# Will this change to a Trainium2 kernel pass its check?

The kernel runs 3 model parts in a row (gemma, jetmoe, whisper) on the 8 cores of one Trainium2 chip. It is written with Tile and Bass and kept as a source tree under src/, which a build step joins into one file. The check builds it, runs it in the instruction-level simulator with the race detector on, and compares the outputs with a reference. The source before the change passes.

## The change

~~~diff
--- a/src/common/sync.py
+++ b/src/common/sync.py
@@ -50,4 +50,7 @@
         if queue:
             instruction.then_inc(queue[0], 1)
         self.owed = queue[1:]
+    def settle(self, issue):
+        while self.owed:
+            self(issue())
 
--- a/src/jetmoe/body.py
+++ b/src/jetmoe/body.py
@@ -5,15 +5,15 @@
 from src.common.sync import section, shift_code
 from src.jetmoe.combine import finish_sums, hand_on, send_rows, start_sums
 from src.jetmoe.config import (
-    AHEAD, BATCHES, COMPLETE, DOWN, E, HALVES, HIDDEN, LAST, N_GROUPS, N_PIECES, SEND_BEHIND, SENDS, SHARED_AT, TB,
+    AHEAD, BATCHES, COMPLETE, DOWN, E, HALVES, HIDDEN, LAST, N_GROUPS, N_PIECES, SEND_BEHIND, SENDS, SHARED_AT, SUMS_AT, TB,
 )
 from src.jetmoe.dispatch import (
     evacuate_gathered, evacuate_half, evacuate_tile, gather_tile, norm_scales, slot_scales_prepare, sum_squares,
     transpose_tile,
 )
-from src.jetmoe.down import copy_rows, cut_windows, down_pieces, turn_windows
+from src.jetmoe.down import add_nothing, copy_rows, cut_windows, down_pieces, turn_windows
 from src.jetmoe.overflow import recompute_dense
-from src.jetmoe.plan import DOWN_BANKS, LATE
+from src.jetmoe.plan import CUT_BANKS, DOWN_BANKS, LAST_BANKS, LATE, TURN_BANKS
 from src.jetmoe.route import load_slots_in_use, load_window_starts
 from src.jetmoe.routed import activate_gate, gate_projection, multiply_up, up_projection
 from src.jetmoe.shared import (
@@ -34,7 +34,7 @@
         "transpose:1 gather:1 half:1:0:act half:1:1:dve squares:1 preload:silu",
         "products:0",
         """norms:0:2 products:1 activate:0 activate:1 resume squares:2 transpose:2 gather:2 take:2 norms:2:3 turn:0
-        products:2 turn:1 activate:2""",
+        products:2 activate:2 turn:1""",
     )
     play(k, order[step], STAGES)
     if step == TB - 1:
@@ -80,28 +80,41 @@
         done(p.sent, TB, k.s_send, k.hs_all, k.wsd, *(shared_down_bank(k, b) for b in range(2)))
         summing = [k.bank[b] for b, (first, _) in enumerate(DOWN_BANKS) if first < DOWN[0][3]]
         done(p.summed, TB, k.hid, *summing, *k.ring.read())
-def down_section(k, p):
-    with section(k.tc, "down") as done:
-        for i, groups in enumerate(BATCHES):
-            done(p.rows[groups[-1]], 2, k.y_send[i])
-        done(p.rows[N_GROUPS - 1], 2, k.yw, k.c.ident, k.hid, *k.bank)
-        last = [i for i in k.ring.last_pieces() if i >= 2 * N_PIECES + SHARED_AT]
-        for n, i in enumerate(last):
-            done(p.spent, n + 1, k.ring.slots[i % k.ring.n])
-        p.down.spent = p.spent
-        down_pieces(k, p, range(SHARED_AT, COMPLETE[0] + 2))
+def take_pieces(k, p, done, first, end):
+    last = [n for n in range(first, end) if not k.ring.has_later(2 * N_PIECES + n)]
+    for count, n in enumerate(last):
+        done(p.spent, count + 1, k.ring.slots[(2 * N_PIECES + n) % k.ring.n])
+    down_pieces(k, p, range(first, end))
+    return p.spent, len(last)
+def cut_and_copy(k, p, groups):
+    for which in (DVE, ACT):
+        for g in groups:
+            cut_windows(k, p, g, which)
+        for g in groups:
+            copy_rows(k, p, g, which)
+def rows_section(k, p):
+    with section(k.tc, "rows") as done:
+        take_pieces(k, p, done, SHARED_AT, COMPLETE[0] + 2)
         turn_windows(k, p, 0)
         turn_windows(k, p, 1)
-        down_pieces(k, p, range(COMPLETE[0] + 2, len(DOWN)))
-        turn_windows(k, p, 2)
-        turn_windows(k, p, 3)
-        for which in (DVE, ACT):
-            for groups in ((0, 1), (2, 3)):
-                for g in groups:
-                    cut_windows(k, p, g, which)
-                for g in groups:
-                    copy_rows(k, p, g, which)
+        cut_and_copy(k, p, [g for i in AHEAD for g in BATCHES[i]])
+        for i in AHEAD:
+            done(p.rows[BATCHES[i][-1]], 2, k.y_send[i])
+        done(p.rows[BATCHES[AHEAD[-1]][-1]], 2, k.yw, k.c.ident, k.hid, *k.bank)
         k.nc.gpsimd.wait_ge(k.ring.freed, SEND_BEHIND)
+def pieces_section(k, p, first, end):
+    with section(k.tc, f"pieces{first}") as done:
+        reached = take_pieces(k, p, done, first, end)
+        p.settle(lambda: add_nothing(k))
+        done(*reached, k.hid, *(k.bank[b] for b in LAST_BANKS))
+def last_section(k, p):
+    with section(k.tc, "last") as done:
+        take_pieces(k, p, done, SUMS_AT, len(DOWN))
+        for g in BATCHES[LAST]:
+            turn_windows(k, p, g)
+        cut_and_copy(k, p, BATCHES[LAST])
+        used = {b for g in BATCHES[LAST] for b in (*CUT_BANKS[g].values(), *TURN_BANKS[g])}
+        done(p.rows[N_GROUPS - 1], 2, k.yw, k.c.ident, k.hid, k.y_send[LAST], *(k.bank[b] for b in sorted(used)))
 def routed_expert(k):
     p = k.p
     gate_up_section(k, p)
@@ -121,19 +134,25 @@
     with k.tc.If(flag > 0):
         recompute_dense(k)
 def down_and_sums(k, between):
+    p = k.p
     shared_rows_exchange(k)
     k.ex_hidden.settle()
-    down_section(k, k.p)
-    k.free(*(f"slot{i}" for i in range(k.ring.n)))
-    k.finished_tiles()
+    p.down.spent = p.spent
+    rows_section(k, p)
+    k.own_tiles()
     k.rows = {i: send_rows(k, i) for i in AHEAD}
-    k.ex_root = open_exchange(k, k.finished, len(BATCHES), 0, "c")
     for i in AHEAD:
         for g in BATCHES[i]:
             start_sums(k, g)
+    pieces_section(k, p, COMPLETE[0] + 2, SUMS_AT)
+    for i in AHEAD:
         finish_batch(k, i)
         hand_on(k, i)
     k.handed = k.copied
+    last_section(k, p)
+    k.free(*(f"slot{i}" for i in range(k.ring.n)))
+    k.finished_tiles()
+    k.ex_root = open_exchange(k, k.finished, len(BATCHES), 0, "c")
     between()
     for g in BATCHES[LAST]:
         start_sums(k, g)
--- a/src/jetmoe/config.py
+++ b/src/jetmoe/config.py
@@ -29,6 +29,7 @@
 IN_SBUF = (2, 4, 6)
 DOWN = [(r, 2, 0, 10) for r in range(0, 22, 2)] + [(r, min(5, 22 - r), 10, 6) for r in range(0, 22, 5)]
 COMPLETE = (10, 10, 15, 15)
+SUMS_AT = 14
 SEND_BEHIND = 2 * N_PIECES + COMPLETE[0] + 1
 FSJ = FSL // 16
 HALVES = ((0, 6), (6, FSJ))
--- a/src/jetmoe/down.py
+++ b/src/jetmoe/down.py
@@ -3,7 +3,7 @@
 from src.common.products import take
 from src.common.ring import Sums
 from src.jetmoe.config import CAP, COMPLETE, DOWN, GROUPS, NF, N_GROUPS, PER_BANK, STRIDE, WIN, in_batch
-from src.jetmoe.plan import CUT_BANKS, DOWN_BANKS, TURN_BANKS
+from src.jetmoe.plan import CUT_BANKS, DOWN_BANKS, LAST_BANKS, TURN_BANKS
 from src.jetmoe.routed import slots_matmul
 def down_sums(k):
     return Sums(k.bank, DOWN_BANKS, CAP, STRIDE)
@@ -27,6 +27,9 @@
             w, start, last = piece[:, ts(a * cols + c, P)], fb == 0 and sums.opens(blk), fb == NF - 1
             mm = slots_matmul(k, sums[blk], w, k.hid[:, fb, :], fb == 0, start=start, stop=last)
             p.down.took(n, mm, *([ends[blk]] if last and blk in ends else ()))
+def add_nothing(k):
+    place = k.bank[LAST_BANKS[0]][:, PER_BANK * STRIDE : PER_BANK * STRIDE + 1]
+    return k.nc.tensor.matmul(place, k.c.zeros[:, 0:P], k.c.zero_columns(1), start=False, stop=False, skip_group_check=True)
 def cut_windows(k, p, g, which):
     if which not in CUT_BANKS[g]:
         return
--- a/src/jetmoe/layer.py
+++ b/src/jetmoe/layer.py
@@ -40,10 +40,11 @@
         self.hs_last = tile("last", "hs_last", [P, TURNS, 2, 16])
         self.sg_last = tile("last", "sg_last", [P, FSL], F32)
         self.s_send = tile("s_send", "s_send", [P, TB, DSL])
-    def finished_tiles(self):
+    def own_tiles(self):
         self.own = [
             self.tile("own_last" if i == LAST else "own", f"own{i}", [OWN, batch_width(i)]) for i in range(len(BATCHES))
         ]
+    def finished_tiles(self):
         self.near, self.far = [], []
         for i, in_sbuf in enumerate(IN_SBUF):
             n, rows = batch_width(i), T - in_sbuf * OWN
--- a/src/jetmoe/plan.py
+++ b/src/jetmoe/plan.py
@@ -46,6 +46,7 @@
 CUT_BANKS = ({DVE: 0, ACT: 1}, {DVE: 2, ACT: 3}, {DVE: 4}, {ACT: 5})
 TURN_BANKS = ((6, 7), (0, 1), (2, 3), (4, 5))
 SUM_BANKS = ({DVE: 2, ACT: 3}, {DVE: 6, ACT: 7}, {ACT: 0}, {ACT: 1})
+LAST_BANKS = (4, 5)
 LATE_BANKS = (0, 1)
 LATE, KEPT = ("own", "small", "y_recv_last", "y_send_last"), ("near", "next", "own_last")
 
--- a/src/schedule.py
+++ b/src/schedule.py
@@ -44,14 +44,14 @@
     jetmoe_body.routed_expert(moe)
     text = Whisper(program, program.outs[2], moe.following[0:TEXT_TOKENS, :])
     with program.tc.manual_schedule():
-        jetmoe_body.down_and_sums(moe, lambda: whisper_body.first_stages(text))
+        jetmoe_body.down_and_sums(moe, lambda: (whisper_body.first_stages(text), store_rows(gemma)))
         gemma.map.close()
         moe.map.let_go(*(bank for bank in range(N_BANKS) if bank not in LATE_BANKS))
         moe.free(*(region for region in moe.map.regions if region not in (*LATE, *KEPT)))
         whisper_body.token_path(
             text, moe.handed, lambda: jetmoe_body.finish_last(moe),
             [lambda: collect(moe, AHEAD), lambda: collect(moe, (LAST,))],
-            [lambda: (store_rows(gemma), store_moe(moe, AHEAD)), lambda: store_moe(moe, (LAST,))],
+            [lambda: store_moe(moe, AHEAD), lambda: store_moe(moe, (LAST,))],
         )
 def feed(moe, slots, pieces=None, **how):
     moe.slots(*slots)
~~~

## Review

The diff splits down_section in src/jetmoe/body.py into rows_section, pieces_section and last_section, and moves finish_batch and hand_on between them. This look follows from those hunks: which waits, semaphores and orders did the old down_section and down_and_sums set, and in what order did they release banks and slots?

~~~text
$ cat -n src/jetmoe/body.py | sed -n '48,127p'
48	def connect_hidden(k):
49	    k.hidden_tiles()
50	    landings = [tile for _, _, landing in k.beside for tile in landing]
51	    sends = len(HALVES) * len(HIDDEN) + len(k.beside)
52	    k.ex_hidden = open_exchange(k, [k.hs_all, *landings], sends, 1, "b", patient=False)
53	def connect(k, following):
54	    k.received_tiles(following)
55	    remote = [k.s_recv, *k.y_recv, k.following]
56	    k.ex = open_exchange(k, remote, SENDS, 1, "a", patient=False)
57	def shared_expert(k):
58	    play(k, "load_slots", STAGES)
59	def gate_up_section(k, p):
60	    nc = k.nc
61	    with section(k.tc, "gate_up") as done:
62	        k.shape_reg = nc.tensor.shape_register(0)
63	        nc.tensor.move_shape([k.shape_reg], [[(1, k.n_slots)]])
64	        shared_activate(k, TB - 1, p)
65	        gate_projection(k, p)
66	        activate_gate(k, p)
67	        up_projection(k, p)
68	        multiply_up(k, p)
69	        used = [k.hsT[-1], k.hs_last, k.sg_last, k.rstd, k.c.ident, k.rs_wide, k.pick, k.slot_rstd]
70	        done(p.tile3, 4, *used, k.hid, *k.bank, *k.ring.read())
71	        done(p.upped, N_BANKS, k.sg, k.hT)
72	def down_start_section(k, p):
73	    with section(k.tc, "down_start") as done:
74	        p.down = Reader(k.ring, k.nc.tensor, p, 2 * N_PIECES, len(DOWN), P)
75	        down_pieces(k, p, range(SHARED_AT))
76	        k.nc.tensor.wait_ge(p.upped, N_BANKS)
77	        for b in range(TB):
78	            shared_down_products(k, p, b)
79	        take_shared_rows(k, p)
80	        done(p.sent, TB, k.s_send, k.hs_all, k.wsd, *(shared_down_bank(k, b) for b in range(2)))
81	        summing = [k.bank[b] for b, (first, _) in enumerate(DOWN_BANKS) if first < DOWN[0][3]]
82	        done(p.summed, TB, k.hid, *summing, *k.ring.read())
83	def down_section(k, p):
84	    with section(k.tc, "down") as done:
85	        for i, groups in enumerate(BATCHES):
86	            done(p.rows[groups[-1]], 2, k.y_send[i])
87	        done(p.rows[N_GROUPS - 1], 2, k.yw, k.c.ident, k.hid, *k.bank)
88	        last = [i for i in k.ring.last_pieces() if i >= 2 * N_PIECES + SHARED_AT]
89	        for n, i in enumerate(last):
90	            done(p.spent, n + 1, k.ring.slots[i % k.ring.n])
91	        p.down.spent = p.spent
92	        down_pieces(k, p, range(SHARED_AT, COMPLETE[0] + 2))
93	        turn_windows(k, p, 0)
94	        turn_windows(k, p, 1)
95	        down_pieces(k, p, range(COMPLETE[0] + 2, len(DOWN)))
96	        turn_windows(k, p, 2)
97	        turn_windows(k, p, 3)
98	        for which in (DVE, ACT):
99	            for groups in ((0, 1), (2, 3)):
100	                for g in groups:
101	                    cut_windows(k, p, g, which)
102	                for g in groups:
103	                    copy_rows(k, p, g, which)
104	        k.nc.gpsimd.wait_ge(k.ring.freed, SEND_BEHIND)
105	def routed_expert(k):
106	    p = k.p
107	    gate_up_section(k, p)
108	    with k.tc.manual_schedule():
109	        k.hidden += shared_gather_send(k, 2)
110	        k.ex_hidden.to_root(k.beside, everyone=True)
111	        load_window_starts(k)
112	        written = {DVE: k.hid, ACT: k.sg, POOL: k.rstd}
113	        shift_code(k.nc, {which: (n, written[which]) for which, n in LEAP.items()})
114	    for arrival in k.hidden:
115	        k.ex_hidden.arrive(arrival)
116	    down_start_section(k, p)
117	    k.free("hs_all")
118	    k.row_tiles()
119	def overflow_check(k):
120	    flag = k.nc.values_load(k.flag[:], min_val=0, max_val=N_CORES * E + E)
121	    with k.tc.If(flag > 0):
122	        recompute_dense(k)
123	def down_and_sums(k, between):
124	    shared_rows_exchange(k)
125	    k.ex_hidden.settle()
126	    down_section(k, k.p)
127	    k.free(*(f"slot{i}" for i in range(k.ring.n)))
~~~

The lines showed one old section announcing k.y_send, k.yw, k.hid and the banks by p.rows and ring slots by p.spent. The diff adds settle in src/common/sync.py and uses done with p.spent in src/jetmoe/body.py. From these hunks: how do section, done and the semaphore classes turn a count into a wait, and what does owed hold?

~~~text
$ cat -n src/common/sync.py | sed -n '1,70p'
1	from contextlib import contextmanager
2	from concourse import mybir
3	from src.common.hw import SP, engine
4	class Semaphores:
5	    def __init__(self, tc):
6	        self.tc, self.held = tc, {}
7	    def get(self, name):
8	        if name not in self.held:
9	            self.held[name] = self.tc.alloc_semaphore(name)
10	        return self.held[name]
11	    def ring(self, name, n):
12	        return [self.get(f"{name}{i}") for i in range(n)]
13	    def engines(self, *names):
14	        return [self.get(f"by_{name}") for name in names]
15	@contextmanager
16	def section(tc, name, after=None):
17	    listed = {}
18	    def done(sem, value, *tiles):
19	        listed.setdefault((sem, value), []).extend(tile[:] for tile in tiles)
20	    with tc.tile_critical(name=name, done=listed) as inner:
21	        if after is not None:
22	            start_after(tc, inner, after)
23	        yield done
24	def start_after(tc, instruction, earlier, reason="(no reason given)"):
25	    info = mybir.DependencyInfo(mybir.DependencyClass.Sync, mybir.DependencyReason.DATA)
26	    tc.add_manual_dep(instruction, earlier.ins.name, info, reason=reason)
27	def no_wait(tc, later, earlier, reason):
28	    tc.declare_no_dep(later.ins, earlier.ins, reason=reason)
29	def shift_code(nc, nops):
30	    for which, (n, tile) in nops.items():
31	        waiter = engine(nc, which)
32	        for _ in range(n):
33	            waiter.keepalive_nop([waiter.lower_ap(tile[:])])
34	def look_back(nc, *spent, on=SP):
35	    waiter = engine(nc, on)
36	    waiter.keepalive_nop([waiter.lower_ap(tile[:]) for tile in spent])
37	def in_turn(completed, jobs, first=0):
38	    for n, (on, issue, sem) in enumerate(jobs):
39	        on.wait_ge(completed, first + n + 1)
40	        issue().then_inc(sem, 1)
41	class Signals:
42	    def __init__(self, sems, *names, **rings):
43	        self.owed = []
44	        for name in names:
45	            setattr(self, name, sems.get(name))
46	        for name, n in rings.items():
47	            setattr(self, name, sems.ring(name, n))
48	    def __call__(self, instruction, *sems):
49	        queue = [*self.owed, *sems]
50	        if queue:
51	            instruction.then_inc(queue[0], 1)
52	        self.owed = queue[1:]
~~~

The lines showed that a Signals call puts one increment on an instruction and keeps the rest in owed for later calls, while section passes its (semaphore, value) table to tile_critical. The diff replaces k.ring.last_pieces by k.ring.has_later and sets spent on p.down, a Reader. In src/common/ring.py: does has_later exist, and on which instruction does spent get its increment?

~~~text
$ cat -n src/common/ring.py | sed -n '1,80p'
1	from math import prod
2	from typing import NamedTuple
3	from src.common.hw import ts
4	from src.common.sync import section
5	class Piece(NamedTuple):
6	    src: object
7	    shape: tuple
8	class Ring:
9	    def __init__(self, program, n, pieces):
10	        self.tc, self.nc, sems = program.tc, program.nc, program.sems
11	        self.fed, self.freed, self.issued = sems.ring("fed", n), sems.get("freed"), sems.get("issued")
12	        self.n, self.pieces, self.slots = n, list(pieces), {}
13	        self.parts = [1] * len(self.pieces)
14	        self.used = {}
15	    def feed(self, name, numbers, after=None, parts=1):
16	        sync = self.nc.sync
17	        with section(self.tc, name, after) as done:
18	            done(self.issued, 1, *(self.slots[slot] for slot in sorted({i % self.n for i in numbers})))
19	            sync.sem_inc(self.issued, 1)
20	            for i in numbers:
21	                if i >= self.n:
22	                    sync.wait_ge(self.freed, i - self.n + 1)
23	                src, shape = self.pieces[i]
24	                dst, self.parts[i], width = self._place(i, shape), parts, shape[-1] // parts
25	                for n in range(parts):
26	                    at = (slice(None),) * len(shape) + (ts(n, width),)
27	                    sync.dma_start(out=dst[at], in_=src[at]).then_inc(self.fed[i % self.n], 16)
28	    def _place(self, i, shape):
29	        dst = self.slots[i % self.n][:, 0 : prod(shape)]
30	        return dst.rearrange("p (a d) -> p a d", a=shape[0]) if len(shape) == 2 else dst
31	    def wait(self, engine, i):
32	        engine.wait_ge(self.fed[i % self.n], 16 * sum(self.parts[i % self.n : i + 1 : self.n]))
33	    def piece(self, i):
34	        self.used[i % self.n] = self.slots[i % self.n]
35	        return self.slots[i % self.n]
36	    def read(self):
37	        used, self.used = list(self.used.values()), {}
38	        return used
39	    def has_later(self, i):
40	        return i + self.n < len(self.pieces)
41	    def last_pieces(self):
42	        return [i for i in range(len(self.pieces)) if not self.has_later(i)]
43	class Sums:
44	    def __init__(self, banks, spans, width, stride):
45	        self.banks, self.spans, self.width, self.stride = banks, spans, width, stride
46	    def find(self, n):
47	        return next((b, n - first) for b, (first, count) in enumerate(self.spans) if first <= n < first + count)
48	    def opens(self, n):
49	        return self.find(n)[1] == 0
50	    def completes(self, n):
51	        b, place = self.find(n)
52	        return place == self.spans[b][1] - 1
53	    def __getitem__(self, n):
54	        b, place = self.find(n)
55	        return self.banks[b][:, place * self.stride : place * self.stride + self.width]
56	    def all_of(self, b):
57	        columns = self.banks[b][:, 0 : self.spans[b][1] * self.stride]
58	        return columns.rearrange("p (a s) -> p a s", s=self.stride)[:, :, 0 : self.width]
59	def spans(count, per_bank):
60	    return [(first, min(per_bank, count - first)) for first in range(0, count, per_bank)]
61	class Reader:
62	    def __init__(self, ring, engine, signal, first, pieces, block, spent=None):
63	        self.ring, self.engine, self.signal, self.first, self.spent = ring, engine, signal, first, spent
64	        self.left = [prod(ring.pieces[first + n].shape) // block for n in range(pieces)]
65	        self.waited = 0
66	    def piece(self, n):
67	        while self.waited <= n:
68	            self.ring.wait(self.engine, self.first + self.waited)
69	            self.waited += 1
70	        return self.ring.piece(self.first + n)
71	    def took(self, n, instruction, *sems):
72	        self.left[n] -= 1
73	        if self.left[n] == 0:
74	            sems = [*sems, self.ring.freed]
75	            if self.spent is not None and not self.ring.has_later(self.first + n):
76	                sems.append(self.spent)
77	        self.signal(instruction, *sems)
~~~

The lines showed has_later exists at lines 39-40, and took appends freed when a piece's last block is issued, then spent if the piece has no later one (has_later), so spent can be delayed in owed. From the down.py hunks: which sums do the last matmuls before each section border end, which banks do cut_windows, turn_windows and copy_rows use, and what column does add_nothing write?

~~~text
$ cat -n src/jetmoe/down.py | sed -n '1,75p'
1	import concourse.bass as bass
2	from src.common.hw import ACT, BF16, DVE, N_CORES, P, engine, ts
3	from src.common.products import take
4	from src.common.ring import Sums
5	from src.jetmoe.config import CAP, COMPLETE, DOWN, GROUPS, NF, N_GROUPS, PER_BANK, STRIDE, WIN, in_batch
6	from src.jetmoe.plan import CUT_BANKS, DOWN_BANKS, TURN_BANKS
7	from src.jetmoe.routed import slots_matmul
8	def down_sums(k):
9	    return Sums(k.bank, DOWN_BANKS, CAP, STRIDE)
10	def down_order(n):
11	    _, rows, col, cols = DOWN[n]
12	    groups = [GROUPS[g] for g in range(N_GROUPS) if COMPLETE[g] == n]
13	    spans = [range(first - col, first - col + count) for first, count in groups] or [range(cols)]
14	    return [(a, c) for span in spans for a in range(rows) for c in span]
15	def down_pieces(k, p, pieces):
16	    seen, sums = 0, down_sums(k)
17	    for n in pieces:
18	        row, _, col, cols = DOWN[n]
19	        piece = p.down.piece(n)
20	        ends = {sum(GROUPS[g]) - 1: p.full[g] for g in range(N_GROUPS) if COMPLETE[g] == n}
21	        for a, c in down_order(n):
22	            fb, blk = row + a, col + c
23	            need = max(sums.find(blk)[0], fb // PER_BANK) + 1
24	            if n <= COMPLETE[0] and need > seen:
25	                k.nc.tensor.wait_ge(p.upped, need)
26	                seen = need
27	            w, start, last = piece[:, ts(a * cols + c, P)], fb == 0 and sums.opens(blk), fb == NF - 1
28	            mm = slots_matmul(k, sums[blk], w, k.hid[:, fb, :], fb == 0, start=start, stop=last)
29	            p.down.took(n, mm, *([ends[blk]] if last and blk in ends else ()))
30	def cut_windows(k, p, g, which):
31	    if which not in CUT_BANKS[g]:
32	        return
33	    b, sums = CUT_BANKS[g][which], down_sums(k)
34	    at, n = DOWN_BANKS[b]
35	    engine(k.nc, which).wait_ge(p.full[g], 1)
36	    for c in range(N_CORES):
37	        src = sums.all_of(b)[:, :, bass.ds(k.start_of[c], WIN)].rearrange("p a (u r) -> p a u r", u=2)
38	        last = take(k.nc, which, k.yw[:, at : at + n, :, c, :], src)
39	    last.then_inc(p.cut[g], 1)
40	def turn_windows(k, p, g):
41	    nc = k.nc
42	    first, n = GROUPS[g]
43	    nc.tensor.wait_ge(p.cut[g], len(CUT_BANKS[g]))
44	    if g and TURN_BANKS[g] == TURN_BANKS[g - 1]:
45	        nc.tensor.wait_ge(p.rows[g - 1], 2)
46	    for u, b in enumerate(TURN_BANKS[g]):
47	        tb = k.bank[b][:].bitcast(BF16)
48	        for a in range(n):
49	            mm = nc.tensor.transpose(tb[:, ts(a, P)], k.yw[:, first + a, u].rearrange("p s r -> p (s r)"), k.c.ident[:])
50	            p(mm, *[p.turned[g]] * (a == n - 1))
51	def copy_rows(k, p, g, which):
52	    _, n = GROUPS[g]
53	    u = (DVE, ACT).index(which)
54	    engine(k.nc, which).wait_ge(p.turned[g], u + 1)
55	    i, at = in_batch(g)
56	    src, dst = k.bank[TURN_BANKS[g][u]][:].bitcast(BF16)[:, 0 : n * P], k.y_send[i][:, u, at : at + n * P]
57	    take(k.nc, which, dst, src).then_inc(p.rows[g], 1)
~~~

The ring question was answered: has_later exists at lines 39-40 of src/common/ring.py and spent follows freed. From the diff's plan.py and config.py hunks: where are DOWN_BANKS, STRIDE, PER_BANK, BATCHES, AHEAD, SUM_BANKS, N_PIECES, SHARED_AT and their kin defined and used across src?

~~~text
$ grep -rnE '\b(DOWN_BANKS|STRIDE|PER_BANK|BATCHES|AHEAD|SUM_BANKS|SHARED_AT|N_PIECES|CAP|GROUPS|NF|zero_columns|N_SLOTS|SPAN) *=|def zero_columns|Ring\(|\bzeros =|SUM_BANKS\[' src
src/jetmoe/config.py:8:NF = F // P
src/jetmoe/config.py:14:CAP = 168
src/jetmoe/config.py:16:STRIDE = 170
src/jetmoe/config.py:17:PER_BANK = 3
src/jetmoe/config.py:20:N_PIECES = ND * F // PIECE
src/jetmoe/config.py:23:SHARED_AT = 6
src/jetmoe/config.py:25:GROUPS = ((0, 6), (6, 4), (10, 3), (13, 3))
src/jetmoe/config.py:27:BATCHES = ((0,), (1,), (2, 3))
src/jetmoe/layer.py:17:        self.ring = Ring(program, RING, weight_pieces(self.ins))
src/jetmoe/plan.py:45:DOWN_BANKS = ((0, 3), (3, 3), (6, 2), (8, 2), (10, 3), (13, 3))
src/jetmoe/plan.py:48:SUM_BANKS = ({DVE: 2, ACT: 3}, {DVE: 6, ACT: 7}, {ACT: 0}, {ACT: 1})
src/jetmoe/combine.py:10:    width, (_, at) = GROUPS[g][1] * P // len(SUM_BANKS[g]), in_batch(g)
src/jetmoe/combine.py:11:    for n, (which, b) in enumerate(SUM_BANKS[g].items()):
src/whisper/config.py:7:NF = 6
src/gemma/config.py:15:CAP = 50.0
src/common/constants.py:24:    def zero_columns(self, n):
~~~

The lines showed bank 4 and 5 sums use columns below 510 (three blocks at stride 170), and add_nothing writes column 510. Hazards: add_nothing on unwritten PSUM; p.spent counts restarting in three sections; k.own placed before ring slots are freed; sums sharing banks 2 and 3 with turns; k.ex_root opened later. From plan.py: where do own, near and the slots lie?

~~~text
$ cat -n src/jetmoe/plan.py | sed -n '1,60p'
1	from src.common.arena import SLOT, area
2	from src.common.hw import ACT, DVE
3	REGIONS = dict(
4	    gates=area("A", 4416, 160),
5	    small=area("H1", 0, 2 * SLOT),
6	    ws=area("D2", 4608, 11264),
7	    hT=area("D0 D1", 20992, 5376),
8	    last=area("C", 2 * SLOT, 1088),
9	    more=area("H2", 4096, 640),
10	    xT=area("D0 D1", 26368, 8192),
11	    hsT=area("F", 13824, 4608),
12	    hsT_last=area("D0 D1", 34560, 1536),
13	    s_send=area("D2", 2 * SLOT, 2048),
14	    hs_all=area("F", 0, 11264),
15	    next=area("F", 11264, 2560),
16	    s_recv=area("H2", 0, 4096),
17	    y_recv=area("A B", 0, 5120),
18	    y_recv_last=area("A B", 5120, 3072),
19	    near=area("E", 0, 8704),
20	    own=area("H2", 19520, 2560),
21	    own_last=area("H2", 22720, 1536),
22	    sg=area("H2", 4736, 14784),
23	    hid=area("D0 D1", 26368, 7392),
24	    yw=area("D2", SLOT, SLOT),
25	    y_send=area("F G", 13920, 5120),
26	    y_send_last=area("F G", 24576, 3072),
27	    slot0=area("H1", 2 * SLOT, SLOT),
28	    slot1=area("C", 0, SLOT),
29	    slot2=area("C", SLOT, SLOT),
30	    slot3=area("D0", 0, SLOT),
31	    slot4=area("D3", 0, SLOT),
32	    slot5=area("D3", SLOT, SLOT),
33	    slot6=area("H0", 0, SLOT),
34	    slot7=area("H0", SLOT, SLOT),
35	    slot8=area("H0", 2 * SLOT, SLOT),
36	    slot9=area("D2", 0, SLOT),
37	    slot10=area("D2", SLOT, SLOT),
38	    slot11=area("E", 0, SLOT),
39	    slot12=area("D0", SLOT, SLOT),
40	    slot13=area("G", 0, SLOT),
41	    dense=area("C"),
42	    dense_w=area("H1", 2 * SLOT, SLOT),
43	)
44	BANKS = dict(route=6, weigh=7)
45	DOWN_BANKS = ((0, 3), (3, 3), (6, 2), (8, 2), (10, 3), (13, 3))
46	CUT_BANKS = ({DVE: 0, ACT: 1}, {DVE: 2, ACT: 3}, {DVE: 4}, {ACT: 5})
47	TURN_BANKS = ((6, 7), (0, 1), (2, 3), (4, 5))
48	SUM_BANKS = ({DVE: 2, ACT: 3}, {DVE: 6, ACT: 7}, {ACT: 0}, {ACT: 1})
49	LATE_BANKS = (0, 1)
50	LATE, KEPT = ("own", "small", "y_recv_last", "y_send_last"), ("near", "next", "own_last")
~~~

The plan lines put own in H2 from byte 19520 and own_last in H2 from 22720, apart from every slot area on lines 27-40, while near shares area E with slot11 at byte 0. The diff calls finish_batch and hand_on before open_exchange sets k.ex_root. From src/jetmoe/combine.py: do start_sums, finish_sums or hand_on use k.ex_root, k.near or k.finished?

~~~text
$ cat -n src/jetmoe/combine.py | sed -n '1,75p'
1	from src.common.exchange import hand_over
2	from src.common.hw import P, SP, ts
3	from src.common.products import accumulate, take
4	from src.common.topology import arms
5	from src.jetmoe.config import GROUPS, IN_SBUF, OWN, TB, batch_columns, in_batch
6	from src.jetmoe.plan import SUM_BANKS
7	def send_rows(k, i):
8	    return k.ex.scatter_rows(k.y_recv[i][:], k.y_send[i][:], later=True)
9	def sum_places(k, g):
10	    width, (_, at) = GROUPS[g][1] * P // len(SUM_BANKS[g]), in_batch(g)
11	    for n, (which, b) in enumerate(SUM_BANKS[g].items()):
12	        yield slice(at + n * width, at + (n + 1) * width), k.bank[b][0:OWN, 0:width], which
13	def own_rows(k, cols):
14	    return [(k.pick_own[:], k.x_own[:, cols])]
15	def own_terms(k, cols):
16	    return [*own_rows(k, cols), (k.c.ident[0:OWN, 0:OWN], k.s_recv[:, cols])]
17	def start_sums(k, g, terms_of=own_terms):
18	    at = batch_columns(in_batch(g)[0]).start
19	    for cols, ob, _ in sum_places(k, g):
20	        terms = terms_of(k, slice(at + cols.start, at + cols.stop))
21	        accumulate(k.nc, ob, terms, stop=False, skip_group_check=True)
22	def finish_sums(k, g):
23	    i = in_batch(g)[0]
24	    for cols, ob, _ in sum_places(k, g):
25	        pairs = [(k.weigh[:, u, :], k.y_recv[i][:, u, cols]) for u in range(2)]
26	        accumulate(k.nc, ob, pairs, start=False, skip_group_check=True)
27	    for cols, ob, which in sum_places(k, g):
28	        k.copied = take(k.nc, which, k.own[i][:, cols], ob)
29	def collect(k, batches):
30	    def part(i, own, near, far):
31	        def slot(rank):
32	            if rank < IN_SBUF[i]:
33	                return near[ts(rank % 2, OWN), rank // 2, :]
34	            return far[ts(rank - IN_SBUF[i], OWN), :]
35	        return slot, own[:], [near[:]] + ([far[:, :]] if far is not None else [])
36	    parts = [part(i, k.own[i], k.near[i], k.far[i]) for i in batches]
37	    return k.ex_root.sends_to_root(parts, everyone=True)
38	def hand_on(k, i):
39	    cols, width = batch_columns(i), k.following.shape[1]
40	    if cols.start < width:
41	        n = min(cols.stop, width) - cols.start
42	        hand_over(k.ex, k.following, k.own[i][0:OWN:TB, 0:n], slice(cols.start, cols.start + n))
43	def store(k, batches):
44	    for core in arms(k.tc, [SP]):
45	        for i, near, far in [(i, k.near[i], k.far[i]) for i in batches] if core.rank == 0 else ():
46	            out, first = k.out[:, batch_columns(i)].rearrange("(b q) f -> b q f", b=TB), IN_SBUF[i] * OWN // TB
47	            for b in range(TB):
48	                k.stream.store((out[b, 0:first].rearrange("(a q) f -> q a f", q=P // TB), near[b::TB]))
49	            if far is not None:
50	                k.stream.store((out[:, first:], far[:, :].rearrange("(q b) f -> b q f", b=TB)))
~~~

From the section calls in src/common/sync.py line 20: tile_critical takes a done table of semaphore values. Open hazard: take_pieces restarts its p.spent count in three sections. Where in lib/concourse does tile_critical define done, and does it rebase or clear the semaphore at the section's start or end?

~~~text
$ grep -rnE 'tile_critical|done *: *|sem_base|baseline|rebase|done_values|\bdone\b.*(sem|value)' lib/concourse
(library or docs, not printed)
~~~

The combine lines showed that finish_sums uses k.own and hand_on k.ex and k.own, that start_sums, finish_sums and hand_on use neither k.ex_root nor k.near, and that collect there uses both and store uses k.near. The grep pointed to lib/concourse/tile_rust.pyi lines 849-854 for tile_critical. Open hazard from take_pieces: are the done values relative to the section's start, and what may a later section's increments do to an earlier wait?

~~~text
$ cat -n lib/concourse/tile_rust.pyi | sed -n '847,926p'
(library or docs, not printed)
~~~

Those lines of lib/concourse/tile_rust.pyi gave only a signature, so the question on relative counts stayed unanswered. Among the open hazards from the diff are the restarted p.spent counts in take_pieces and add_nothing's accumulation into column 510. In docs: what is said of done tables and semaphores shared between sections, and of start=False on a PSUM bank?

~~~text
$ grep -rnE 'done=|done table|semaphore.{0,60}(section|tile_critical)|(section|tile_critical).{0,80}semaphore|start=(True|False)|start flag|skip_group_check' docs
(library or docs, not printed)
~~~

The docs grep answered the p.spent question: docs/trainium-docs/programming-models/02-tile.md line 147 counts done values from the section's entry; memories/02-psum.md lines 14 and 129 have a start clear the bits of its whole bank, on the quadrants that its matmul writes, so that the next matmul with start=False onto bytes not written since overwrites them. From the body.py hunk: what do finish_batch and the rest of down_and_sums wait for, and does anything before open_exchange use k.ex_root or k.finished?

~~~text
$ cat -n src/jetmoe/body.py | sed -n '123,175p'
123	def down_and_sums(k, between):
124	    shared_rows_exchange(k)
125	    k.ex_hidden.settle()
126	    down_section(k, k.p)
127	    k.free(*(f"slot{i}" for i in range(k.ring.n)))
128	    k.finished_tiles()
129	    k.rows = {i: send_rows(k, i) for i in AHEAD}
130	    k.ex_root = open_exchange(k, k.finished, len(BATCHES), 0, "c")
131	    for i in AHEAD:
132	        for g in BATCHES[i]:
133	            start_sums(k, g)
134	        finish_batch(k, i)
135	        hand_on(k, i)
136	    k.handed = k.copied
137	    between()
138	    for g in BATCHES[LAST]:
139	        start_sums(k, g)
140	    k.rows[LAST] = send_rows(k, LAST)
141	    k.ex_root.meet(*k.finished)
142	    k.ex.settle()
143	    overflow_check(k)
144	def finish_batch(k, i):
145	    k.ex.arrive(k.rows[i])
146	    for g in BATCHES[i]:
147	        finish_sums(k, g)
148	def finish_last(k):
149	    finish_batch(k, LAST)
150	    k.map.let_go()
151	    k.free(*LATE)
~~~

From add_nothing, own_tiles and store_rows in the diff: which lines define the constants' zeros and zero_columns, the bank tiles, the ring length RING, AHEAD and finished, and where do zeros and store_rows serve elsewhere in src, so that operand types, widths, lifetimes and the new store position can be judged?

~~~text
$ grep -rnE 'zeros\b|zero_columns|store_rows|RING\b|finished\b|\bAHEAD\b.*=|LAST\b.*= |\.bank = |bank\(|psum.*512|def row_tiles|SLOT *=|def collect' src
src/jetmoe/dispatch.py:16:def half_bank(k, h):
src/jetmoe/dispatch.py:20:    transpose_all(k.nc, k.c.ident[:], [(half_bank(k, j // 8)[:, j % 8, :], x[:, j, :]) for j in range(ND)])
src/jetmoe/dispatch.py:26:    take_blocks(k.nc, which, k.xT[b % 2][:, js, :], half_bank(k, h), k.gT[:, js], wide=which == DVE)
src/jetmoe/body.py:80:        done(p.sent, TB, k.s_send, k.hs_all, k.wsd, *(shared_down_bank(k, b) for b in range(2)))
src/jetmoe/body.py:130:    k.ex_root = open_exchange(k, k.finished, len(BATCHES), 0, "c")
src/jetmoe/body.py:140:    k.rows[LAST] = send_rows(k, LAST)
src/jetmoe/body.py:141:    k.ex_root.meet(*k.finished)
src/jetmoe/config.py:22:RING = 14
src/jetmoe/config.py:28:AHEAD, LAST = (0, 1), 2
src/jetmoe/layer.py:6:    BATCHES, CAP, D, DSL, FSJ, FSL, HIDDEN, IN_SBUF, LAST, ND, NF, N_GROUPS, OWN, PIECE, RING, T, TB, TURNS, batch_width,
src/jetmoe/layer.py:17:        self.ring = Ring(program, RING, weight_pieces(self.ins))
src/jetmoe/layer.py:25:        self.bank = self.map.hold(range(N_BANKS), [P, 512])
src/jetmoe/layer.py:52:        self.finished = [*self.near, *(far[:, :] for far in self.far if far is not None)]
src/jetmoe/layer.py:57:    def row_tiles(self):
src/jetmoe/route.py:36:    ps = k.psum("route", [P, 512])
src/jetmoe/shared.py:4:def shared_bank(k, b):
src/jetmoe/shared.py:7:    out = shared_bank(k, b)[:, 0 : 2 * FSL].rearrange("p (n f) -> p n f", n=2)
src/jetmoe/shared.py:10:    nc, bank = k.nc, shared_bank(k, b)
src/jetmoe/shared.py:51:def shared_down_bank(k, b):
src/jetmoe/shared.py:54:    return shared_down_bank(k, b)[:, ts(b // 2, DSL)]
src/jetmoe/combine.py:29:def collect(k, batches):
src/whisper/cross_attn.py:11:    s = k.psum("cross_scores", [120, 3, 512], turn=j)
src/whisper/body.py:122:def token_path(k, finished, finish, collects, stores):
src/whisper/body.py:123:    first_loads(k, finished)
src/whisper/cross_kv.py:26:        cell["ps"] = k.psum(bank(), [P, P])
src/whisper/cross_kv.py:37:        ps = k.psum(bank(), [P, P])
src/whisper/cross_kv.py:56:        cell["ps"] = k.psum(bank(), [P, 320])
src/whisper/cross_kv.py:66:    def bank():
src/whisper/vectors.py:21:    with k.nc.allow_low_precision("sums of one 1 and zeros"):
src/whisper/vectors.py:53:        ps = k.psum(bank(), [P, 3])
src/whisper/vectors.py:61:        k.lnB, out = feature_columns(k, "tokens", k.rowsB, "lnB", bank(), BF16, NK)
src/whisper/vectors.py:64:        ps = k.psum(bank(), [80, 2, 7])
src/whisper/vectors.py:71:        ps = spread(k, k.b_cv[:], bank())
src/schedule.py:5:from src.gemma.down import keep_own, sent_rows, store as store_rows
src/schedule.py:54:            [lambda: (store_rows(gemma), store_moe(moe, AHEAD)), lambda: store_moe(moe, (LAST,))],
src/gemma/body.py:42:    k.c.make_zeros()
src/common/products.py:54:        k.nc.tensor.matmul(out, k.c.zeros[:, 0:P], k.c.zero_columns(2 * ZEROS), start=True, stop=True)
src/common/arena.py:5:SLOT = 8192
src/common/arena.py:44:    def bank(self, bank, shape, dtype, name):
src/common/arena.py:68:        tiles = [self.arena.bank(bank, shape, dtype, f"{self.layer}_held") for bank in banks]
(51 lines in all)
~~~

The last lines showed RING = 14, banks of 512 columns, k.c.zeros and zero_columns used likewise at src/common/products.py:54, and lines 144-147 without k.ex_root. They did not show the lifetime of zeros or the body of store_rows, which stay open. Does the changed kernel pass the check?

## Verdict

1. The change cuts down_section into three sections, moves the AHEAD sums between them, and opens ex_root and stores gemma's rows at new places.
2. p.spent restarts its count in each section. 02-tile.md:147 counts from the section's entry, so the values are relative.
3. Signals (sync.py:48-52) puts one increment on an instruction. took (ring.py:71-77) appends freed, then spent, so piece 13 leaves spent owed. settle puts it on add_nothing within the section, before the count closes. After pieces 11 and 15 the transposes of turn_windows carry it (down.py:48-50).
4. add_nothing writes column 3 * 170 = 510 of a 512-column bank (layer.py:25), beyond the three sums. Piece 11 starts bank 4 at fb == 0 (down.py:27), which clears the bank's bits (02-psum.md:14, 129), so the zero overwrites.
5. AHEAD sums use banks 2, 3, 6 and 7 (plan.py:48), open sums 4 and 5. Rows releases the banks at p.rows[1] = 2, after piece 11 and the turns. The last turns reuse 2 and 3 after finish_sums in traced order, which Tile likely keeps.
6. own lies in H2 at 19520, after sg's end 4736 + 14784; no slot is in H2. near still follows the freeing of slots. hand_on uses k.ex (combine.py:42).
7. Open: the lifetime of zeros, exchange order and store_rows. These weigh most, but a failure there is not likely.

Forecast: passes.

## The check

~~~text
tile_stack_gemma_jetmoe_whisper_b.py: 50 modules, 3286 lines
Relative error of output 0 in the simulator: 8.000e-03
Relative error of output 1 in the simulator: 9.048e-03
Relative error of output 2 in the simulator: 1.020e-02
1 passed
~~~

## What the pass rests on

The changed kernel passed, with output errors between 8.000e-03 and 1.020e-02, which does not show why. The choice that likely carries it is settle in pieces_section, which places piece 13's owed spent inside the section. In docs: what does Tile do when a value in done= is not reached by the body's increments?

~~~text
$ grep -rnE '^\* It |never reach|not reach|reaches? (it|the value)|Tile (stops|raises|refuses)' docs/trainium-docs/programming-models/02-tile.md
(library or docs, not printed)
~~~

This look goes to docs/trainium-docs/programming-models/02-tile.md, to which the earlier docs grep pointed at lines 135-169, for the rules of done=. What do those lines say of a listed semaphore whose increments fall short in the body, and of an increment that arrives in a later section?

~~~text
$ cat -n docs/trainium-docs/programming-models/02-tile.md | sed -n '134,172p'
(library or docs, not printed)
~~~

The read of docs/trainium-docs/programming-models/02-tile.md answered: by line 161 the compile stops if Tile can count the body's increments and they miss the largest listed value, and line 168 wants exactly that value added on every path. Does pieces_section without p.settle leave p.spent one short, and how does the check report that?

pieces_section lists p.spent = 2 for its second ring slot, k.hid and banks 4 and 5. took queues freed before spent, and Signals puts one increment on an instruction, so piece 13's last matmul carries freed while its spent stays in owed. No further PE instruction of that body takes it; settle issues add_nothing for that. Without settle the body adds spent once, and the increment falls on piece 14's first matmul in last_section. Tile should count 1 against the listed 2 and refuse the kernel at the build.

~~~diff
--- a/src/jetmoe/body.py
+++ b/src/jetmoe/body.py
@@ -105,7 +105,7 @@
 def pieces_section(k, p, first, end):
     with section(k.tc, f"pieces{first}") as done:
         reached = take_pieces(k, p, done, first, end)
-        p.settle(lambda: add_nothing(k))
+        pass
         done(*reached, k.hid, *(k.bank[b] for b in LAST_BANKS))
 def last_section(k, p):
     with section(k.tc, "last") as done:
~~~

Refused: the build stops at the section pieces12, with a message that its body adds 1 to the semaphore spent while done= lists the value 2. No simulator run follows.

~~~text
tile_stack_gemma_jetmoe_whisper_b.py: 50 modules, 3286 lines
E   AssertionError: tile_critical(done=...) (traced at src/common/sync.py:20): the body adds 1 to Sem168 (spent), but done= lists 2
1 failed
~~~

## Why

In src/common/sync.py, Signals puts one increment on an instruction and keeps the rest in owed. In src/common/ring.py, took appends freed before spent, so piece 13's last matmul carries freed and leaves spent owed. In pieces_section of src/jetmoe/body.py, p.settle issues add_nothing to carry it, so the body reaches the listed p.spent value of 2. The changed kernel passed; without settle the build refused it: "the body adds 1 to Sem168 (spent), but done= lists 2". The runs do not isolate the bank reuse, the choice of column 510, the lifetime of k.c.zeros or the earlier store_rows.

The kernels that passed had later tensor-engine instructions in the same section to take the last owed spent, transposes or add_nothing, and the one that failed left it past the section's end.

Read before the verdict: src/jetmoe/body.py:48-127, src/common/sync.py:1-70, src/common/ring.py:1-80, src/jetmoe/down.py:1-75, src/jetmoe/plan.py:1-60, src/jetmoe/combine.py:1-75, lib/concourse/tile_rust.pyi:847-926, src/jetmoe/body.py:123-175.
